# Will this change to a Trainium2 kernel pass its check?

The kernel runs 3 model parts in a row (tinystar, lstm, stablelm) on the 8 cores of one Trainium2 chip. It is written with Tile and Bass and kept as a source tree under src/, which a build step joins into one file. The check builds it, runs it in the instruction-level simulator with the race detector on, and compares the outputs with a reference. The source before the change passes.

## The change

~~~diff
--- a/src/duet.py
+++ b/src/duet.py
@@ -44,8 +44,8 @@
         return piece
     def stored(self, *tensors):
         return lambda s: s.hold(s.dve, s.stated + 1, *tensors)
-    def own_inputs(self, s):
-        project.own_columns(s, self.c, self.ls, s.dve)
+    def own_inputs(self, i):
+        return lambda s: project.own_columns(s, self.c, self.ls, s.dve, i)
     def own_rows(self, *steps):
         def piece(s):
             for i, n in enumerate(steps):
@@ -83,17 +83,17 @@
     def turned_mix(self, half):
         return lambda s: self.decode.turn(s, half)
     def ahead(self):
-        return {0: {FORGET: (self.warm(6),)}, 2: {FORGET: (self.own_rows(1),), IN: (self.first_rows(1),)}, 5: {FORGET: (self.weigh(1),)},
+        return {0: {FORGET: (self.warm(3),)}, 2: {FORGET: (self.own_rows(1),), IN: (self.first_rows(1),)}, 5: {FORGET: (self.weigh(1),)},
                 7: {FORGET: (self.taken(1),), CELL: (self.total(0), self.total(1)), OUT: (self.turned_mix(0), self.turned_mix(1))}}
     def turned(self, s):
         heads.turned(s, self.arena, self.c, self.sl)
     def pieces(self):
         low, high, y0, y1 = (0, 1), (2, 3), list(self.outputs.y0.values()), self.outputs.y1
         return (
-            (self.second_drive, self.pump(2), self.drive(1, low), self.turn(6)),
-            (self.drive(1, high), self.own_inputs, self.pump(2), self.drive(2, low), self.own_rows(0), self.first_rows(0), self.warm(3, 7), self.decode.prepare,
+            (self.second_drive, self.pump(2), self.warm(4), self.turn(9)),
+            (self.own_inputs(0), self.pump(2), self.drive(1, low + high), self.own_rows(0), self.first_rows(0), self.drive(2, low), self.decode.prepare,
              self.turn(3), self.stored(y0[0])),
-            (self.pump(3), self.drive(2, high), self.drive(3, low + high), self.warm(4, 7), self.turn(3)),
+            (self.pump(3), self.drive(2, high), self.drive(3, low + high), self.warm(4, 7), self.own_inputs(1), self.fold(1), self.own_inputs(2)),
             (self.pump(2), self.turned, self.fold(2), self.qkv(0), self.qkv(1), self.rotate, self.stored(y0[1])),
             (self.own_columns, self.pump(2), self.queries, self.scores(0), self.pump(1), self.rows(0), self.new_scores, self.scores(1), self.weigh(0),
              self.rows(1)),
@@ -110,7 +110,8 @@
         mixes = [lambda h=h: self.exchange.gather(sl.mixall[h][:].rearrange("p r u b -> p r (u b)"), sl.mixt[h][:].rearrange("p u b -> p (u b)"))
                  for h in range(2)]
         ahead = {2: [lambda: self.exchange.gather(sl.x[:], ls.first[:])], 7: mixes}
-        behind = (first(0), first(1) + store(0), [], first(2) + store(1), first(3, 0), first(4) + store(2, 3), first(5) + store(4),
+        inputs = lambda i: [lambda: start.send_inputs(ls, self.exchange, i)]
+        behind = (inputs(1) + first(0), inputs(2) + first(1) + store(0), [], first(2) + store(1), first(3, 0), first(4) + store(2, 3), first(5) + store(4),
                   self.rows_sent(1) + store(5) + [lambda i=i: out.store_rows(i, act=True) for i in range(2)])
         return [(ahead.get(n, []), b) for n, b in enumerate(behind)]
     def rows_sent(self, *pairs):
@@ -118,13 +119,12 @@
     def run(self, outputs):
         self.outputs = outputs
         lanes, arena, c, ls, sl, ahead = self.lanes, self.arena, self.c, self.ls, self.sl, self.ahead()
-        start.send_inputs(ls, self.exchange)
+        start.send_inputs(ls, self.exchange, 0)
         with Section(lanes, "start_state") as s:
             start.start_state(s, arena, c, ls)
             for n in (1, 2):
                 heads.shift(s, arena, c, sl, n, 1 + n)
             c.table(s, Act.Exp)
-            heads.fold(s, sl, 1)
         for n, (pieces, sends) in enumerate(zip(self.pieces(), self.sends())):
             steps.run(lanes, arena, c, ls, n, self.stream, self.exchange, pieces, sends, ahead.get(n, {}))
             if n == 2:
--- a/src/lstm/cell.py
+++ b/src/lstm/cell.py
@@ -1,5 +1,5 @@
 from src.common.types import P, Act, Alu
-from src.lstm.config import CELL, FORGET, FT, IN, KT, OUT, SEQS
+from src.lstm.config import CELL, FORGET, FT, IN, KT, OUT, SEQS, sent
 PAIR = (0, 1, 0, 2)
 ORDER = (FORGET, IN, CELL, OUT)
 def gate(arena, i, t, q):
@@ -21,7 +21,7 @@
                 last = nc.tensor.matmul(out, lhsT=p.w_in[:, k, q * P:(q + 1) * P], rhs=p.inputs(2 * i + t, k), start=i > 0 and q == IN and k == 0,
                                         stop=False, skip_group_check=True)
     s.pe.mark(last)
-    s.done(s.pe, p.w_in, *(p.xt[min(2 * i + t, 1)] for t in steps), arena.pairs[PAIR[i]])
+    s.done(s.pe, p.w_in, *(p.xt[sent(2 * i + t)[0]] for t in steps), arena.pairs[PAIR[i]])
 def back(s, arena, p, i, t, q, state):
     for k in range(KT):
         last = s.lanes.nc.tensor.matmul(gate(arena, i, t, q), lhsT=p.w_back[:, k, q * P:(q + 1) * P], rhs=state[:, k, :],
--- a/src/lstm/config.py
+++ b/src/lstm/config.py
@@ -3,5 +3,10 @@
 FT = 6
 FIRST_I, PER = 32, 12
 IN, FORGET, CELL, OUT = range(4)
-AHEAD = (1, STEPS - 1)
+AHEAD = (2, 4, 2)
+def sent(n):
+    i = 0
+    while n >= AHEAD[i]:
+        n, i = n - AHEAD[i], i + 1
+    return i, n
 
--- a/src/lstm/plan.py
+++ b/src/lstm/plan.py
@@ -1,10 +1,10 @@
 from src.common.types import BF16, F32, P
 from src.common.norm import STATS
-from src.lstm.config import AHEAD, FT, HID, KT, PER, SEQS, STEPS
+from src.lstm.config import AHEAD, FT, HID, KT, PER, SEQS, STEPS, sent
 class Plan:
     def inputs(self, n, k):
-        src = self.xt[0] if n == 0 else self.xt[1]
-        return src[:].rearrange("p r (n f b) -> p n f r b", f=FT, b=PER)[:, max(n - 1, 0), k]
+        i, at = sent(n)
+        return self.xt[i][:].rearrange("p r (n f b) -> p n f r b", f=FT, b=PER)[:, at, k]
     def __init__(self, arena):
         early = arena.region("act", skip=3072)
         self.xt = [early.take(f"ls_xt{i}", [P, 8, n * FT * PER], BF16) for i, n in enumerate(AHEAD)]
@@ -12,7 +12,11 @@
         self.state = [act.take(f"ls_state{i}", [P, KT, SEQS], BF16) for i in range(STEPS)]
         h0t = act.at
         self.h0t = act.take("ls_h0t", [P, KT, SEQS], BF16)
-        self.xown = arena.place("ls_xown", [P, STEPS, SEQS], BF16, h0t)
+        at = h0t
+        self.xown = []
+        for i, n in enumerate(AHEAD):
+            self.xown.append(arena.place(f"ls_xown{i}", [P, n, SEQS], BF16, at))
+            at += n * SEQS * 2
         act = arena.region("act", skip=36 * 1024)
         self.send = [act.take(f"ls_send{i}", [P, SEQS], BF16) for i in range(2)]
         self.cell = [act.take(f"ls_cell{i}", [P, SEQS], F32) for i in range(2)]
--- a/src/lstm/project.py
+++ b/src/lstm/project.py
@@ -2,27 +2,30 @@
 from src.common import moves
 from src.common.norm import beside, features
 from src.common.types import P
-from src.lstm.config import AHEAD, FT, KT, PER, SEQS
+from src.lstm.config import FT, KT, PER, SEQS, sent
 FIRST = (slice(0, SEQS), slice(SEQS, P))
-def own_columns(s, c, p, lane):
+def own_columns(s, c, p, lane, i):
     copy = s.lanes.nc.scalar.copy if lane is s.act else s.lanes.nc.vector.tensor_copy
-    for i, n in enumerate(AHEAD):
-        src = p.xt[i][:].rearrange("p r (n f b) -> p n f r b", f=FT, b=PER)[:, :, bass.ds(c.pid % FT, 1)]
-        out = p.xown[:, i:i + n, :].rearrange("p n (f r b) -> p n f r b", f=1, r=8)
-        lane.mark(copy(out, src))
-    lane.mark(copy(p.natural[:].rearrange("p (b r) -> p r b", r=8), c.ident[0:SEQS, 0:SEQS].rearrange("p (r b) -> p r b", r=8)))
-    s.give(p.xown.name, lane)
-    s.hand(lane, p.xown, p.natural)
-    s.done(lane, c.ident, *p.xt)
+    src = p.xt[i][:].rearrange("p r (n f b) -> p n f r b", f=FT, b=PER)[:, :, bass.ds(c.pid % FT, 1)]
+    out = p.xown[i][:].rearrange("p n (f r b) -> p n f r b", f=1, r=8)
+    lane.mark(copy(out, src))
+    s.give(p.xown[i].name, lane)
+    s.hand(lane, p.xown[i])
+    s.done(lane, p.xt[i])
+    if i == 0:
+        lane.mark(copy(p.natural[:].rearrange("p (b r) -> p r b", r=8), c.ident[0:SEQS, 0:SEQS].rearrange("p (r b) -> p r b", r=8)))
+        s.hand(lane, p.natural)
+        s.done(lane, c.ident)
 def rows(s, arena, c, p, n, bank, lane):
     nc, (y1, t) = s.lanes.nc, p.rows(n)
     ps = arena.bank(bank)[0:SEQS, 0:P]
-    s.claim(s.pe, bank, p.xown.name)
+    i, at = sent(n)
+    s.claim(s.pe, bank, p.xown[i].name)
     for k in range(KT):
         nc.tensor.matmul(ps, lhsT=p.state[n][:, k, :], rhs=p.w_own[:, k, :], start=k == 0, stop=False)
-    nc.tensor.matmul(ps, lhsT=p.xown[:, n, :], rhs=c.ident[:], start=False, stop=False)
+    nc.tensor.matmul(ps, lhsT=p.xown[i][:, at, :], rhs=c.ident[:], start=False, stop=False)
     k = s.pe.mark(nc.tensor.matmul(ps, lhsT=c.ones[:, 0:SEQS], rhs=p.b_out[:], start=False, stop=True))
-    s.done(s.pe, p.w_own, p.state[n], p.xown, p.b_out, c.ident, c.ones, arena.pairs[bank // 2])
+    s.done(s.pe, p.w_own, p.state[n], p.xown[i], p.b_out, c.ident, c.ones, arena.pairs[bank // 2])
     k = moves.copy_after(s, lane, y1[:, t, :], ps, (s.pe, k))
     s.give(bank, lane, k)
     s.give(("rows", n), lane, k)
--- a/src/lstm/start.py
+++ b/src/lstm/start.py
@@ -15,11 +15,9 @@
     for lane, _ in ready:
         s.done(lane, p.y0)
     s.done(s.pe, p.y0, c.ident, arena.pairs[3])
-def send_inputs(p, exchange):
-    first = 0
-    for xt, n in zip(p.xt, AHEAD):
-        exchange.gather(xt[:], p.xsend[:, first:first + n].rearrange("p n f b -> p (n f b)"))
-        first += n
+def send_inputs(p, exchange, i):
+    first, n = sum(AHEAD[:i]), AHEAD[i]
+    exchange.gather(p.xt[i][:], p.xsend[:, first:first + n].rearrange("p n f b -> p (n f b)"))
 def start_state(s, arena, c, p):
     nc = s.lanes.nc
     ps = arena.bank16(4)
--- a/src/schedule.py
+++ b/src/schedule.py
@@ -6,7 +6,7 @@
 from src.duet import Duet, Early
 from src.outputs import Outputs
 from src.lstm import load as lstm_load
-from src.lstm.config import STEPS
+from src.lstm.config import AHEAD, STEPS
 from src.lstm.plan import Plan as LstmPlan
 from src.stablelm import load as stablelm_load
 from src.stablelm.keys import Keys
@@ -14,7 +14,7 @@
 from src.tinystar import layers as tinystar
 from src.tinystar import load as tinystar_load
 from src.tinystar.plan import Plan as TinystarPlan
-SENDS = 2 + 2 * 2 + 2 + STEPS + 6 + 1 + STEPS // 2 + 1 + 2 + 2 + 1
+SENDS = 2 + 2 * 2 + len(AHEAD) + STEPS + 6 + 1 + STEPS // 2 + 1 + 2 + 2 + 1
 DMAS = RING + 5
 def all_loads(ins, c, ts, ls, sl):
     first, second = tinystar_load.loads(ins, ts, 0), tinystar_load.loads(ins, ts, 1)
~~~

## Review

The diff splits the gathers of inputs into three (AHEAD 2, 4, 2) and moves own_inputs, the fold and the sends in src/duet.py. This look reads that file from the first line: which step pieces stand there, and what do the moved pieces call?

~~~text
$ cat -n src/duet.py | sed -n '1,80p'
1	from src.common import norm
2	from src.common.order import Section
3	from src.common.types import Act
4	from src.common.warm import warm
5	from src.lstm import cell, project, start, steps
6	from src.lstm.config import CELL, FORGET, IN, OUT
7	from src.stablelm import attend, heads, load, output
8	class Early:
9	    def __init__(self, lanes, arena, c, ls, sl, keys, ins, vectors):
10	        self.arena, self.c, self.ls, self.sl, self.keys, self.ins, self.lane = arena, c, ls, sl, keys, ins, vectors
11	    def vectors(self, s):
12	        load.small(s, self.ins, self.sl, self.lane)
13	    def columns(self, s):
14	        load.columns(s, self.arena, self.c, self.sl, 4)
15	    def hidden(self, s):
16	        self.keys.turn(s, 20)
17	    def wait(self, s):
18	        heads.shift(s, self.arena, self.c, self.sl, 0, 4)
19	        heads.fold(s, self.sl, 0)
20	    def hand_over(self, s, ready):
21	        start.turned(s, self.arena, self.c, self.ls, ready)
22	class Duet:
23	    def __init__(self, lanes, arena, c, ls, sl, keys, stream, exchange):
24	        self.lanes, self.arena, self.c, self.ls, self.sl, self.stream, self.exchange = lanes, arena, c, ls, sl, stream, exchange
25	        self.keys, self.decode, self.own = keys, attend.Decode(lanes.nc, arena, c, sl), lanes.dma()
26	    def turn(self, n):
27	        return lambda s: self.keys.turn(s, n)
28	    def pump(self, n, behind=False):
29	        def piece(s):
30	            if behind:
31	                s.sp.wait(s.dve, s.dve.n)
32	            self.stream.pump(s, n, 2)
33	        return piece
34	    def drive(self, i, quarters, step=(0, 1)):
35	        return lambda s: cell.drive(s, self.arena, self.ls, i, quarters, step)
36	    def second_drive(self, s):
37	        self.drive(0, range(4), (1,))(s)
38	    def fold(self, n):
39	        return lambda s: heads.fold(s, self.sl, n)
40	    def warm(self, n, bank=5):
41	        def piece(s):
42	            warm(s, self.arena, bank, self.c.ident[:], self.ls.w_back[:, 0, :], n)
43	            s.done(s.pe, self.c.ident)
44	        return piece
45	    def stored(self, *tensors):
46	        return lambda s: s.hold(s.dve, s.stated + 1, *tensors)
47	    def own_inputs(self, s):
48	        project.own_columns(s, self.c, self.ls, s.dve)
49	    def own_rows(self, *steps):
50	        def piece(s):
51	            for i, n in enumerate(steps):
52	                project.rows(s, self.arena, self.c, self.ls, n, 7 - i % 2, s.dve if i % 2 else s.act)
53	        return piece
54	    def first_rows(self, n):
55	        return lambda s: project.first_rows(s, self.arena, self.ls, n, 6)
56	    def own_columns(self, s):
57	        load.own_input(s, self.c, self.sl, self.own)
58	    def qkv(self, part):
59	        return lambda s: heads.project(s, self.arena, self.c, self.sl, part)
60	    def rotate(self, s):
61	        heads.rotate(s, self.sl)
62	    def queries(self, s):
63	        heads.spread(s, self.arena, self.c, self.sl, self.decode)
64	    def new_scores(self, s):
65	        heads.new_scores(s, self.arena, self.sl)
66	    def scores(self, g):
67	        return lambda s: self.decode.scores(s, g)
68	    def rows(self, *groups):
69	        return lambda s: self.decode.rows(s, *groups)
70	    def weigh(self, g):
71	        return lambda s: self.decode.weigh(s, g)
72	    def spread(self, g):
73	        return lambda s: self.decode.spread(s, g)
74	    def mixed(self, g):
75	        return lambda s: self.decode.mix(s, g)
76	    def taken(self, half):
77	        def piece(s):
78	            self.decode.take(s, 2 * half)
79	            self.decode.take(s, 2 * half + 1)
80	        return piece
~~~

Lines 34-37 and 47-55 call cell.drive, project.own_columns, project.rows and project.first_rows; the diff changes the first three. The rest of the file holds ahead, pieces, sends and run, which the second, third and fourth hunks change: in which order do the pieces and the sends stand?

~~~text
$ cat -n src/duet.py | sed -n '81,155p'
81	    def total(self, half):
82	        return lambda s: self.decode.total(s, half)
83	    def turned_mix(self, half):
84	        return lambda s: self.decode.turn(s, half)
85	    def ahead(self):
86	        return {0: {FORGET: (self.warm(6),)}, 2: {FORGET: (self.own_rows(1),), IN: (self.first_rows(1),)}, 5: {FORGET: (self.weigh(1),)},
87	                7: {FORGET: (self.taken(1),), CELL: (self.total(0), self.total(1)), OUT: (self.turned_mix(0), self.turned_mix(1))}}
88	    def turned(self, s):
89	        heads.turned(s, self.arena, self.c, self.sl)
90	    def pieces(self):
91	        low, high, y0, y1 = (0, 1), (2, 3), list(self.outputs.y0.values()), self.outputs.y1
92	        return (
93	            (self.second_drive, self.pump(2), self.drive(1, low), self.turn(6)),
94	            (self.drive(1, high), self.own_inputs, self.pump(2), self.drive(2, low), self.own_rows(0), self.first_rows(0), self.warm(3, 7), self.decode.prepare,
95	             self.turn(3), self.stored(y0[0])),
96	            (self.pump(3), self.drive(2, high), self.drive(3, low + high), self.warm(4, 7), self.turn(3)),
97	            (self.pump(2), self.turned, self.fold(2), self.qkv(0), self.qkv(1), self.rotate, self.stored(y0[1])),
98	            (self.own_columns, self.pump(2), self.queries, self.scores(0), self.pump(1), self.rows(0), self.new_scores, self.scores(1), self.weigh(0),
99	             self.rows(1)),
100	            (self.pump(2), self.scores(2), self.scores(3), self.rows(2), self.spread(0), self.rows(3), self.weigh(2), self.qkv(2), self.mixed(0), self.weigh(3),
101	             self.spread(1), self.stored(*y0[2:4])),
102	            (self.pump(3), self.mixed(1), self.spread(2), self.own_rows(3), self.spread(3), self.mixed(2), self.taken(0), self.decode.new_share, self.mixed(3),
103	             self.stored(y0[4])),
104	            (self.own_rows(2, 4, 5, 6), self.stored(y0[5], y1[0])),
105	        )
106	    def sends(self):
107	        ls, sl, out = self.ls, self.sl, self.outputs
108	        first = lambda n, *rows: [lambda: self.exchange.to_first(*(out.rows(ls, i) for i in rows), kept=[out.tokens(ls, n)])]
109	        store = lambda *ns: [lambda: out.store_tokens(*ns)]
110	        mixes = [lambda h=h: self.exchange.gather(sl.mixall[h][:].rearrange("p r u b -> p r (u b)"), sl.mixt[h][:].rearrange("p u b -> p (u b)"))
111	                 for h in range(2)]
112	        ahead = {2: [lambda: self.exchange.gather(sl.x[:], ls.first[:])], 7: mixes}
113	        behind = (first(0), first(1) + store(0), [], first(2) + store(1), first(3, 0), first(4) + store(2, 3), first(5) + store(4),
114	                  self.rows_sent(1) + store(5) + [lambda i=i: out.store_rows(i, act=True) for i in range(2)])
115	        return [(ahead.get(n, []), b) for n, b in enumerate(behind)]
116	    def rows_sent(self, *pairs):
117	        return [lambda: self.exchange.to_first(*(self.outputs.rows(self.ls, i) for i in pairs))]
118	    def run(self, outputs):
119	        self.outputs = outputs
120	        lanes, arena, c, ls, sl, ahead = self.lanes, self.arena, self.c, self.ls, self.sl, self.ahead()
121	        start.send_inputs(ls, self.exchange)
122	        with Section(lanes, "start_state") as s:
123	            start.start_state(s, arena, c, ls)
124	            for n in (1, 2):
125	                heads.shift(s, arena, c, sl, n, 1 + n)
126	            c.table(s, Act.Exp)
127	            heads.fold(s, sl, 1)
128	        for n, (pieces, sends) in enumerate(zip(self.pieces(), self.sends())):
129	            steps.run(lanes, arena, c, ls, n, self.stream, self.exchange, pieces, sends, ahead.get(n, {}))
130	            if n == 2:
131	                with Section(lanes, "statistics") as s:
132	                    heads.statistics(s, sl)
133	                norm.power(lanes, c, sl, self.exchange.cc.last_trigger)
134	                with Section(lanes, "centre") as s:
135	                    heads.centre(s, sl)
136	        for half in range(2):
137	            output.run(lanes, arena, sl, half)
138	        with Section(lanes, "rows") as s:
139	            self.own_rows(7)(s)
140	        rows = [outputs.rows(ls, *at) for at in ((2,), (3, 0), (3, 1))]
141	        last = [(sl.y2all[half][part], sl.y2[half][part], lambda r, half=half, part=part: sl.y2all[half][part, r, :], range(8))
142	                for half, part in enumerate((slice(0, 64), slice(64, 128)))]
143	        self.exchange.to_first(*rows[:2], *last, rows[2], settle=ls.y0[:])
144	        for at in ((2,), (3, 0), (3, 1)):
145	            outputs.store_rows(*at)
146	        for half in range(2):
147	            outputs.store_last(sl.y2all[half], half)
~~~

Lines 92-104 and 112-127 of src/duet.py show piece and send order: the changed code sends part 0 before start_state, part 1 behind step 0 and part 2 behind step 1, while step 1 has drive(2, low). This look reads steps.run, called at line 129: where do sends, ahead work and pieces stand in one step?

~~~text
$ cat -n src/lstm/steps.py | sed -n '1,80p'
1	from src.common.order import Section
2	from src.lstm import cell
3	def run(lanes, arena, c, p, n, stream, exchange, pieces, sends, ahead):
4	    i, t = divmod(n, 2)
5	    with Section(lanes, f"step{n}") as s:
6	        s.early(s.pe, arena.pairs[cell.PAIR[i]])
7	        s.early(s.act, p.gate, p.prod, arena.pairs[cell.PAIR[i]])
8	        s.early(s.dve, p.gate, p.prod, *p.cell, p.send[t])
9	        state = p.state[n - 1] if n else p.h0t
10	        if n == 0:
11	            for q in cell.ORDER:
12	                cell.back(s, arena, p, 0, 0, q, state)
13	        def add(q):
14	            for piece in ahead.get(q, ()):
15	                piece(s)
16	            if n == 0:
17	                cell.drive(s, arena, p, 0, (q,), (0,))
18	                return s.pe.n
19	            return s.pe.mark(cell.back(s, arena, p, i, t, q, state))
20	        cell.advance(s, arena, p, i, t, add)
21	        s.give(p.w_back.name, s.pe)
22	        s.done(s.pe, p.w_back, state, arena.pairs[cell.PAIR[i]])
23	        s.stated = s.dve.n - 1
24	        stream.behind(s, s.dve, s.stated)
25	        for piece in pieces:
26	            piece(s)
27	    for send in sends[0]:
28	        send()
29	    exchange.gather(p.state[n][:], p.send[t][:])
30	    for send in sends[1]:
31	        send()
~~~

Lines 47-55 of src/duet.py call project, and section objects come from src.common.order by line 2. This look reads that file: what do claim, give, hand, done and hold each do, and does a name given in one section reach another?

~~~text
$ cat -n src/common/order.py | sed -n '1,80p'
1	class Lane:
2	    def __init__(self, engine, sem):
3	        self.engine, self.sem, self.n, self.seen = engine, sem, 0, {}
4	    def mark(self, inst, by=1):
5	        inst.then_inc(self.sem, by)
6	        self.n += by
7	        return self.n
8	    def wait(self, other, n):
9	        if n > self.seen.get(other, 0):
10	            self.engine.wait_ge(other.sem, n)
11	            self.seen[other] = n
12	    def wait_self(self):
13	        self.wait(self, self.n)
14	class Lanes:
15	    def __init__(self, tc, dmas):
16	        nc = tc.nc
17	        self.tc, self.nc = tc, nc
18	        self.spare = [tc.alloc_semaphore(f"dma{i}") for i in range(dmas)]
19	        self.pe = Lane(nc.tensor, tc.alloc_semaphore("lane_pe"))
20	        self.act = Lane(nc.scalar, tc.alloc_semaphore("lane_act"))
21	        self.dve = Lane(nc.vector, tc.alloc_semaphore("lane_dve"))
22	        self.pool = Lane(nc.gpsimd, tc.alloc_semaphore("lane_pool"))
23	        self.sp = Lane(nc.sync, None)
24	        self.dmas = []
25	    def dma(self):
26	        lane = Lane(None, self.spare.pop(0))
27	        self.dmas.append(lane)
28	        return lane
29	class Section:
30	    def __init__(self, lanes, name):
31	        self.lanes, self.name, self.keys, self.credits, self.arrivals = lanes, name, {}, {}, {}
32	        self.ends, self.hands, self.banks, self.started = {}, [], {}, []
33	        self.pe, self.act, self.dve, self.pool, self.sp = lanes.pe, lanes.act, lanes.dve, lanes.pool, lanes.sp
34	    def _all(self):
35	        return [self.pe, self.act, self.dve, self.pool, self.sp, *self.lanes.dmas]
36	    def __enter__(self):
37	        for lane in self._all():
38	            lane.n, lane.seen = 0, {}
39	        self.guard = self.lanes.tc.tile_critical(name=self.name, done=self.keys)
40	        self.guard.__enter__()
41	        return self
42	    def done(self, lane, *tensors):
43	        self.banks.update({(lane, t.name): (lane.n, t) for t in tensors if t.name.startswith("banks")})
44	        self.ends.setdefault(lane, {}).update((t.name, t) for t in tensors if not t.name.startswith("banks"))
45	    def hand(self, lane, *tensors, skip=0):
46	        self.hands.append((lane, lane.n + skip, tensors))
47	    def alone(self, c, lane, *tensors):
48	        self.hand(lane, *tensors)
49	        lane.mark(lane.engine.copy(c.spark[:], c.minus_half[:]) if lane is self.act else lane.engine.engine_nop())
50	    def hold(self, lane, n, *tensors):
51	        self.hands.append((lane, n, tensors))
52	        self.early(self.sp, *tensors)
53	    def early(self, lane, *tensors):
54	        lane.engine.clobber_nop([lane.engine.lower_ap(t[:]) for t in tensors])
55	    def give(self, what, lane, n=None):
56	        self.credits.setdefault(what, []).append((lane, lane.n if n is None else n))
57	    def claim(self, lane, *what):
58	        for one in what:
59	            for other, n in self.credits.pop(one, ()):
60	                lane.wait(other, n)
61	    def arrived(self, lane, tensor):
62	        for dma, n in self.arrivals.get(tensor.name, ()):
63	            lane.wait(dma, n)
64	    def load(self, lane, out, in_, *tensors, engine=None, run=None):
65	        cap = {"max_dma_last_dim": run} if run else {}
66	        n = lane.mark((engine or self.lanes.nc.sync).dma_start(out=out, in_=in_, **cap), 16)
67	        if tensors:
68	            self.done(lane, *tensors)
69	        return n
70	    def __exit__(self, *args):
71	        if args[0] is None:
72	            for (lane, _), (n, bank) in self.banks.items():
73	                self.keys.setdefault((lane.sem, n), []).append(bank[:])
74	            for lane, n, tensors in self.hands:
75	                self.keys.setdefault((lane.sem, min(n, lane.n)), []).extend(t[:] for t in tensors)
76	            for lane in self._all():
77	                if lane.n:
78	                    self.keys.setdefault((lane.sem, lane.n), []).extend(t[:] for t in self.ends.get(lane, {}).values())
79	        return self.guard.__exit__(*args)
~~~

src/common/order.py lines 42-63 and 70-79: claim pops credits of its own Section, and each hand is a release key capped at the lane's final count. src/lstm/steps.py lines 20-31: pieces follow advance, sends follow the section. Now src/lstm/cell.py: what does drive claim before writing its banks, and what does it assume of the quarters?

~~~text
$ cat -n src/lstm/cell.py | sed -n '1,80p'
1	from src.common.types import P, Act, Alu
2	from src.lstm.config import CELL, FORGET, FT, IN, KT, OUT, SEQS
3	PAIR = (0, 1, 0, 2)
4	ORDER = (FORGET, IN, CELL, OUT)
5	def gate(arena, i, t, q):
6	    bank = t if q in (FORGET, CELL) else 1 - t
7	    return arena.bank(2 * PAIR[i] + bank)[:, q * SEQS:(q + 1) * SEQS]
8	def inner(q):
9	    return 1.0 if q == CELL else 0.5
10	def fold(s, p):
11	    both = p.w_in[:, 0:2, :]
12	    s.dve.mark(s.lanes.nc.vector.tensor_tensor(both, both, p.w_in[:, FT:KT, :], Alu.add))
13	    s.hand(s.dve, p.w_in)
14	def drive(s, arena, p, i, quarters, steps=(0, 1)):
15	    nc = s.lanes.nc
16	    s.claim(s.pe, ("gates", PAIR[i]))
17	    for q in quarters:
18	        for t in steps:
19	            out = gate(arena, i, t, q)
20	            for k in range(FT):
21	                last = nc.tensor.matmul(out, lhsT=p.w_in[:, k, q * P:(q + 1) * P], rhs=p.inputs(2 * i + t, k), start=i > 0 and q == IN and k == 0,
22	                                        stop=False, skip_group_check=True)
23	    s.pe.mark(last)
24	    s.done(s.pe, p.w_in, *(p.xt[min(2 * i + t, 1)] for t in steps), arena.pairs[PAIR[i]])
25	def back(s, arena, p, i, t, q, state):
26	    for k in range(KT):
27	        last = s.lanes.nc.tensor.matmul(gate(arena, i, t, q), lhsT=p.w_back[:, k, q * P:(q + 1) * P], rhs=state[:, k, :],
28	                                        start=i + t == 0 and q in (FORGET, IN) and k == 0, stop=k == KT - 1, skip_group_check=True)
29	    return last
30	def advance(s, arena, p, i, t, add):
31	    nc = s.lanes.nc
32	    old, new = p.cell[t], p.cell[1 - t]
33	    over = {CELL: FORGET, OUT: IN}
34	    read = {}
35	    for q in ORDER:
36	        if q in over:
37	            s.pe.wait(s.act, read[over[q]])
38	        s.act.wait(s.pe, add(q))
39	        read[q] = s.act.mark(nc.scalar.activation(p.gate[:, q, :], gate(arena, i, t, q), Act.Tanh, bias=p.b_gate[:, q:q + 1], scale=inner(q)))
40	        if q == IN:
41	            s.dve.wait(s.act, read[FORGET])
42	            s.dve.mark(nc.vector.scalar_tensor_tensor(p.prod[:, 1, :], p.gate[:, FORGET, :], 1.0, old[:], Alu.add, Alu.mult))
43	        if q == CELL:
44	            s.dve.wait(s.act, read[q])
45	            s.dve.mark(nc.vector.scalar_tensor_tensor(p.prod[:, 0, :], p.gate[:, IN, :], 1.0, p.gate[:, q, :], Alu.add, Alu.mult))
46	            s.dve.wait_self()
47	            summed = s.dve.mark(nc.vector.tensor_tensor(p.prod[:, 1, :], p.prod[:, 0, :], p.prod[:, 1, :], Alu.add))
48	    s.give(("gates", PAIR[i]), s.act)
49	    s.done(s.act, arena.pairs[PAIR[i]])
50	    s.act.wait(s.dve, summed)
51	    n = s.act.mark(nc.scalar.activation(p.prod[:, 0, :], p.prod[:, 1, :], Act.Tanh, scale=0.5))
52	    s.dve.wait(s.act, read[OUT])
53	    s.dve.mark(nc.vector.tensor_scalar(p.gate[:, OUT, :], p.gate[:, OUT, :], 0.5, 0.5, Alu.mult, Alu.add))
54	    s.dve.wait_self()
55	    s.dve.mark(nc.vector.tensor_scalar(new[:], p.prod[:, 1, :], 0.5, None, Alu.mult))
56	    s.dve.wait(s.act, n)
57	    s.hand(s.act, p.gate, p.prod)
58	    s.done(s.act, p.b_gate)
59	    s.dve.mark(nc.vector.tensor_tensor(p.send[t][:], p.gate[:, OUT, :], p.prod[:, 0, :], Alu.mult))
60	    s.hand(s.dve, p.send[t])
61	    s.dve.mark(nc.vector.engine_nop())
62	    s.hand(s.dve, p.gate, p.prod, *p.cell)
~~~

The diff places three tiles ls_xown0 to ls_xown2 from the address of ls_h0t. This look reads the whole plan in src/lstm/plan.py: which other tiles are placed on those bytes?

~~~text
$ cat -n src/lstm/plan.py | sed -n '1,60p'
1	from src.common.types import BF16, F32, P
2	from src.common.norm import STATS
3	from src.lstm.config import AHEAD, FT, HID, KT, PER, SEQS, STEPS
4	class Plan:
5	    def inputs(self, n, k):
6	        src = self.xt[0] if n == 0 else self.xt[1]
7	        return src[:].rearrange("p r (n f b) -> p n f r b", f=FT, b=PER)[:, max(n - 1, 0), k]
8	    def __init__(self, arena):
9	        early = arena.region("act", skip=3072)
10	        self.xt = [early.take(f"ls_xt{i}", [P, 8, n * FT * PER], BF16) for i, n in enumerate(AHEAD)]
11	        act = arena.region("act", skip=12 * 1024)
12	        self.state = [act.take(f"ls_state{i}", [P, KT, SEQS], BF16) for i in range(STEPS)]
13	        h0t = act.at
14	        self.h0t = act.take("ls_h0t", [P, KT, SEQS], BF16)
15	        self.xown = arena.place("ls_xown", [P, STEPS, SEQS], BF16, h0t)
16	        act = arena.region("act", skip=36 * 1024)
17	        self.send = [act.take(f"ls_send{i}", [P, SEQS], BF16) for i in range(2)]
18	        self.cell = [act.take(f"ls_cell{i}", [P, SEQS], F32) for i in range(2)]
19	        self.gate = act.take("ls_gate", [P, 4, SEQS], F32)
20	        self.prod = act.take("ls_prod", [P, 2, SEQS], F32)
21	        self.xsend = act.take("ls_xsend", [P, STEPS, FT, PER], BF16)
22	        self.y1 = [act.take(f"ls_y1{i}", [SEQS, 2, P], BF16) for i in range(3)] + [act.take(f"ls_y13{i}", [SEQS, 1, P], BF16) for i in range(2)]
23	        self.y0 = arena.region("act", skip=46080).take("y0", [P, FT * P], BF16)
24	        const = arena.region("const", skip=11 * 1024)
25	        self.w_own = const.take("ls_w_own", [P, KT, P], BF16)
26	        self.b_out = const.take("ls_b_out", [P, P], BF16)
27	        self.b_in = const.take("ls_b_in", [4, P], BF16)
28	        self.b_gate = const.take("ls_b_gate", [P, 4], F32)
29	        self.natural = const.take("ls_natural", [SEQS, SEQS], BF16)
30	        raw = arena.region("raw")
31	        self.w_in = raw.take("ls_w_in", [P, KT, 4 * P], BF16)
32	        self.w_back = raw.take("ls_w_back", [P, KT, 4 * P], BF16)
33	        keys = arena.region("keys", skip=60 * 1024 + P)
34	        self.h0 = [keys.take(f"ls_h0{i}", [SEQS, HID // 2], BF16) for i in range(2)]
35	        late = arena.region("ring", skip=62 * 1024)
36	        self.c0 = late.take("ls_c0", [SEQS, P], BF16)
37	        self.first = late.take("ls_first", [P, P // 2 + STATS], F32)
38	    def rows(self, n):
39	        return (self.y1[n // 2], n % 2) if n < STEPS - 2 else (self.y1[n - 3], 0)
~~~

The changed pieces turn(9), fold(1), warm, the constant AHEAD and the tile fields xown, xt, natural and xsend may have other readers or hidden assumptions on order. This look lists them over src: where are they defined and used?

~~~text
$ grep -rnE '\bxown|\bxt\b|natural|xsend|AHEAD|def (fold|shift|turn|turned|warm|prepare|statistics|place|region|take|gather|first_rows)\b|SENDS|squares' src
src/duet.py:26:    def turn(self, n):
src/duet.py:38:    def fold(self, n):
src/duet.py:40:    def warm(self, n, bank=5):
src/duet.py:54:    def first_rows(self, n):
src/duet.py:88:    def turned(self, s):
src/tinystar/ffn.py:41:def statistics(s, arena, c, p, rhs):
src/tinystar/attend.py:67:    def turn(self, g, unit):
src/schedule.py:17:SENDS = 2 + 2 * 2 + 2 + STEPS + 6 + 1 + STEPS // 2 + 1 + 2 + 2 + 1
src/schedule.py:47:    buffers = [*(t[:] for t in (*ts.kvall, *ts.htx, ts.partx, *ls.xt, *ls.state, sl.x, *sl.mixall, *sl.y2all)), *outputs.buffers()]
src/schedule.py:48:    with Exchange(tc, SENDS, buffers) as exchange:
src/common/norm.py:28:def turn(s, c, bank, ps, tiles, ready):
src/common/warm.py:1:def warm(s, arena, bank, lhs, rhs, n):
src/common/moves.py:2:def turn(s, c, out, tiles, rows=slice(0, P)):
src/common/arena.py:15:    def take(self, name, shape, dtype):
src/common/arena.py:29:    def place(self, name, shape, dtype, at):
src/common/arena.py:31:    def region(self, name, skip=0):
src/common/stream.py:27:    def take(self):
src/common/exchange.py:17:    def gather(self, every, mine, pattern="R p f -> S p R f", hold=False):
src/lstm/config.py:6:AHEAD = (1, STEPS - 1)
src/lstm/start.py:4:from src.lstm.config import AHEAD, FIRST_I, KT, PER, SEQS
src/lstm/start.py:5:def turned(s, arena, c, p, ready):
src/lstm/start.py:6:    out = p.xsend[:].rearrange("p s f b -> p f s b")
src/lstm/start.py:13:        s.hand(lane, p.xsend)
src/lstm/start.py:20:    for xt, n in zip(p.xt, AHEAD):
src/lstm/start.py:21:        exchange.gather(xt[:], p.xsend[:, first:first + n].rearrange("p n f b -> p (n f b)"))
src/lstm/start.py:28:    natural = lambda t: t.rearrange("p (k b r) -> p k r b", r=8, b=PER)
src/lstm/start.py:29:    moves.copy_after(s, s.dve, by_core(p.h0t[:]), natural(ps[:, 0:KT * SEQS]), (s.pe, n))
src/lstm/start.py:34:    moves.copy_after(s, s.act, by_core(p.cell[0][:].unsqueeze(1)), natural(ps[:, 0:SEQS]), (s.pe, n))
src/lstm/project.py:5:from src.lstm.config import AHEAD, FT, KT, PER, SEQS
src/lstm/project.py:9:    for i, n in enumerate(AHEAD):
src/lstm/project.py:10:        src = p.xt[i][:].rearrange("p r (n f b) -> p n f r b", f=FT, b=PER)[:, :, bass.ds(c.pid % FT, 1)]
src/lstm/project.py:11:        out = p.xown[:, i:i + n, :].rearrange("p n (f r b) -> p n f r b", f=1, r=8)
src/lstm/project.py:13:    lane.mark(copy(p.natural[:].rearrange("p (b r) -> p r b", r=8), c.ident[0:SEQS, 0:SEQS].rearrange("p (r b) -> p r b", r=8)))
src/lstm/project.py:14:    s.give(p.xown.name, lane)
src/lstm/project.py:15:    s.hand(lane, p.xown, p.natural)
src/lstm/project.py:16:    s.done(lane, c.ident, *p.xt)
src/lstm/project.py:20:    s.claim(s.pe, bank, p.xown.name)
src/lstm/project.py:23:    nc.tensor.matmul(ps, lhsT=p.xown[:, n, :], rhs=c.ident[:], start=False, stop=False)
src/lstm/project.py:25:    s.done(s.pe, p.w_own, p.state[n], p.xown, p.b_out, c.ident, c.ones, arena.pairs[bank // 2])
src/lstm/project.py:31:def first_rows(s, arena, p, n, bank):
(63 lines in all)
~~~

src/lstm/cell.py line 16 claims gate credits. Hazards so far: xown bytes over h0t; queue order of three gathers; gate banks and warm banks; and the changed give in own_columns, which now precedes the natural copy. src/lstm/project.py: who reads p.natural, and which wait covers it?

~~~text
$ cat -n src/lstm/project.py | sed -n '1,50p'
1	import concourse.bass as bass
2	from src.common import moves
3	from src.common.norm import beside, features
4	from src.common.types import P
5	from src.lstm.config import AHEAD, FT, KT, PER, SEQS
6	FIRST = (slice(0, SEQS), slice(SEQS, P))
7	def own_columns(s, c, p, lane):
8	    copy = s.lanes.nc.scalar.copy if lane is s.act else s.lanes.nc.vector.tensor_copy
9	    for i, n in enumerate(AHEAD):
10	        src = p.xt[i][:].rearrange("p r (n f b) -> p n f r b", f=FT, b=PER)[:, :, bass.ds(c.pid % FT, 1)]
11	        out = p.xown[:, i:i + n, :].rearrange("p n (f r b) -> p n f r b", f=1, r=8)
12	        lane.mark(copy(out, src))
13	    lane.mark(copy(p.natural[:].rearrange("p (b r) -> p r b", r=8), c.ident[0:SEQS, 0:SEQS].rearrange("p (r b) -> p r b", r=8)))
14	    s.give(p.xown.name, lane)
15	    s.hand(lane, p.xown, p.natural)
16	    s.done(lane, c.ident, *p.xt)
17	def rows(s, arena, c, p, n, bank, lane):
18	    nc, (y1, t) = s.lanes.nc, p.rows(n)
19	    ps = arena.bank(bank)[0:SEQS, 0:P]
20	    s.claim(s.pe, bank, p.xown.name)
21	    for k in range(KT):
22	        nc.tensor.matmul(ps, lhsT=p.state[n][:, k, :], rhs=p.w_own[:, k, :], start=k == 0, stop=False)
23	    nc.tensor.matmul(ps, lhsT=p.xown[:, n, :], rhs=c.ident[:], start=False, stop=False)
24	    k = s.pe.mark(nc.tensor.matmul(ps, lhsT=c.ones[:, 0:SEQS], rhs=p.b_out[:], start=False, stop=True))
25	    s.done(s.pe, p.w_own, p.state[n], p.xown, p.b_out, c.ident, c.ones, arena.pairs[bank // 2])
26	    k = moves.copy_after(s, lane, y1[:, t, :], ps, (s.pe, k))
27	    s.give(bank, lane, k)
28	    s.give(("rows", n), lane, k)
29	    s.hand(lane, y1)
30	    s.done(lane, arena.pairs[bank // 2])
31	def first_rows(s, arena, p, n, bank):
32	    nc, part = s.lanes.nc, FIRST[n]
33	    ps = arena.bank(bank)[part, 0:P]
34	    s.claim(s.pe, bank, ("rows", n))
35	    n = s.pe.mark(nc.tensor.matmul(ps, lhsT=p.natural[:, 0:part.stop - part.start], rhs=p.y1[0][:, n, :], start=True, stop=True))
36	    out = p.first[part, :]
37	    s.give(bank, s.dve, moves.copy_after(s, s.dve, features(out), ps, (s.pe, n)))
38	    s.dve.wait_self()
39	    s.dve.mark(nc.vector.bn_stats(beside(out), features(out)))
40	    s.hand(s.pe, p.y1[0])
41	    s.done(s.pe, p.natural, arena.pairs[bank // 2])
42	    s.hand(s.dve, p.first)
43	    s.done(s.dve, arena.pairs[bank // 2])
~~~

src/lstm/project.py lines 31-41: first_rows reads p.natural on PE after claiming its bank and ("rows", n), whose credit is an Act one in own_rows(0); the changed give stands before the natural copy. Next, src/stablelm/heads.py: what does the moved fold(1) write, and who reads it before step 3?

~~~text
$ cat -n src/stablelm/heads.py | sed -n '1,75p'
1	from src.common import moves, norm
2	from src.common.types import Act, P, Alu, Axis
3	from src.stablelm.config import BATCH, E, EPS, GROUPS, HEADS, KT, OWN, PER, ROT
4	TURNED = (range(0, 5), range(5, 8))
5	def statistics(s, p):
6	    norm.finish_stats(s, p, EPS, p.x, norm.beside(p.x[:]))
7	def centre(s, p):
8	    out, x = p.xn[:].rearrange("p (r n) -> p r n", n=P), norm.features(p.x[:])
9	    ready = [norm.centre(s, out[:, 4 * h:4 * h + 4], x[:, 4 * h:4 * h + 4], p) for h in range(2)]
10	    s.done(s.dve, p.mv, p.rstd, p.xn, p.x)
11	    return max(ready)
12	def turned(s, arena, c, p):
13	    for h, lane in enumerate((s.dve, s.act)):
14	        tiles = TURNED[h]
15	        s.claim(s.pe, 6 + h)
16	        n = moves.turn(s, c, arena.bank16(6 + h), [p.xn[:, k * P:(k + 1) * P] for k in tiles])
17	        out = p.ht[:, tiles[0]:tiles[-1] + 1, :].rearrange("p k b -> p (k b)")
18	        moves.copy_after(s, lane, out, arena.bank16(6 + h)[:, 0:len(tiles) * P], (s.pe, n))
19	        s.give(6 + h, lane)
20	        s.give(("ht", h), lane)
21	        s.done(lane, p.ht, arena.pairs[3])
22	    s.done(s.pe, p.xn, c.ident, arena.pairs[3])
23	def shift(s, arena, c, p, n, bank):
24	    nc, w = s.lanes.nc, p.w[n]
25	    ps = arena.bank(bank)[:, 0:2]
26	    s.claim(s.pe, bank)
27	    s.arrived(s.pe, w)
28	    for h in range(2):
29	        for k in range(KT):
30	            last = nc.tensor.matmul(ps[:, h:h + 1], lhsT=w[:, k, h * P:(h + 1) * P], rhs=p.shift[:, k:k + 1], start=k + h == 0, stop=k + h == KT,
31	                                    skip_group_check=True)
32	    s.give(w.name, s.pe, s.pe.mark(last))
33	    s.dve.wait(s.pe, s.pe.n)
34	    col = p.shifted[:, 2 * n:2 * n + 2]
35	    s.give(bank, s.dve, moves.copy(s, s.dve, col, ps))
36	    s.dve.wait_self()
37	    for h in range(2):
38	        out = p.bias[:, n * OWN + h * P:n * OWN + (h + 1) * P]
39	        s.dve.mark(nc.vector.scalar_tensor_tensor(out, c.ident[:], col[:, h:h + 1], out, Alu.mult, Alu.add))
40	    s.done(s.pe, w, p.shift, arena.pairs[bank // 2])
41	    s.done(s.dve, p.bias, p.shifted, c.ident, arena.pairs[bank // 2])
42	def fold(s, p, n):
43	    nc, w = s.lanes.nc, p.w[n]
44	    s.claim(s.act, w.name)
45	    for k in range(KT // 2):
46	        s.dve.wait(s.act, s.act.mark(nc.scalar.activation(w[:, k, :], w[:, k, :], Act.Identity, scale=p.gain[:, k:k + 1])))
47	        high = p.gain[:, KT // 2 + k:KT // 2 + k + 1]
48	        s.dve.mark(nc.vector.scalar_tensor_tensor(w[:, k, :], w[:, KT // 2 + k, :], high, w[:, k, :], Alu.mult, Alu.add))
49	    for lane in (s.act, s.dve):
50	        s.done(lane, w, p.gain)
51	def project(s, arena, c, p, n):
52	    nc = s.lanes.nc
53	    bank, cols = 6 + n % 2, slice(n * OWN, (n + 1) * OWN)
54	    s.claim(s.pe, bank)
55	    ps = arena.bank(bank)[:, 0:OWN]
56	    for h in range(2):
57	        s.claim(s.pe, ("ht", h))
58	        for k in TURNED[h]:
59	            nc.tensor.matmul(ps, lhsT=p.ht[:, k, :], rhs=p.w[n][:, k, :], start=k == 0, stop=False)
60	    k = s.pe.mark(nc.tensor.matmul(ps, lhsT=c.ones[:, 0:P], rhs=p.bias[:, cols], start=False, stop=True))
61	    s.give(p.w[n].name, s.pe, k)
62	    lane = s.dve if n % 2 else s.act
63	    s.give(bank, lane, moves.copy_after(s, lane, p.qkv[:, cols], ps, (s.pe, k)))
64	    s.give("qkv", lane)
65	    s.hand(s.pe, p.ht)
66	    s.done(s.pe, p.w[n], p.bias, c.ones, arena.pairs[3])
67	    s.done(lane, p.qkv, arena.pairs[3])
68	def rotate(s, p):
69	    nc = s.lanes.nc
70	    x = p.qkv[:, 0:2 * OWN].rearrange("p (h t r) -> p h t r", h=2 * HEADS, r=ROT)[:, :, 0:2, :]
71	    a, b = (p.rot[:, i, :].rearrange("p (h t r) -> p h t r", t=2, r=ROT) for i in range(2))
72	    s.claim(s.dve, "qkv")
73	    s.dve.wait_self()
74	    s.dve.mark(nc.vector.tensor_tensor(a, x, p.cs[:, 0:2, :].unsqueeze(1).to_broadcast([P, 2 * HEADS, 2, ROT]), Alu.mult))
75	    for t in range(2):
~~~

src/stablelm/heads.py lines 42-50: fold(1) changes sl.w[1] on Act and DVE, and project reads it at line 59, which src/duet.py line 97 places in step 3. Now src/common/stream.py, run by pump(2) behind own_inputs(0): does a pump make PE or Act wait for DVE?

~~~text
$ cat -n src/common/stream.py | sed -n '1,60p'
1	RING = 10
2	RUN, LONG = 512, 1536
3	PAUSE = 600
4	def split(out, in_, n):
5	    return [(out[:, i:i + n], in_[:, i:i + n]) for i in range(0, out.shape[1], n)]
6	class Load:
7	    def __init__(self, tensor, *copies, run=None):
8	        self.tensor, self.copies, self.names, self.run = tensor, copies, [tensor.name], run
9	    def over(self, *tensors):
10	        self.names += [t.name for t in tensors]
11	        return self
12	class Slots:
13	    def __init__(self, tensors):
14	        self.tensors, self.put, self.got = tensors, 0, 0
15	    def free(self, s, *tensors):
16	        s.hand(s.pe, *tensors)
17	        for t in tensors:
18	            s.give(t.name, s.pe)
19	    def load(self, view, run=RUN):
20	        self.put += 1
21	        t = self.tensors[(self.put - 1) % len(self.tensors)]
22	        return Load(t, *split(t[:], view, 1 if run == RUN else 2), run=run)
23	    def halves(self, low, high, run=RUN):
24	        load, n = self.load(low), 1 if run == RUN else 2
25	        half = load.tensor.shape[0] // 2
26	        return Load(load.tensor, *split(load.tensor[0:half], low, n), *split(load.tensor[half:], high, n), run=run)
27	    def take(self):
28	        self.got += 1
29	        return self.tensors[(self.got - 1) % len(self.tensors)]
30	class Stream:
31	    def __init__(self, lanes):
32	        self.lanes = lanes
33	        self.rings = [lanes.dma() for i in range(RING)]
34	        self.loads, self.sent = [], 0
35	    def add(self, loads):
36	        self.loads += loads
37	    def behind(self, s, lane, n):
38	        s.sp.wait(lane, n)
39	        self.lanes.nc.sync.nop(cycle_cnt=PAUSE)
40	    def pump(self, s, n=1, depth=RING):
41	        for load in self.loads[self.sent:self.sent + n]:
42	            lane = self.rings[self.sent % RING]
43	            s.sp.wait(lane, lane.n)
44	            if len(s.started) >= depth:
45	                s.sp.wait(*s.started[-depth])
46	            s.claim(s.sp, *load.names)
47	            for out, in_ in load.copies:
48	                s.load(lane, out, in_, run=load.run)
49	            s.hand(lane, load.tensor)
50	            s.arrivals.setdefault(load.tensor.name, []).append((lane, lane.n))
51	            s.started.append((lane, lane.n))
52	            self.sent += 1
~~~

The Act credit that first_rows claims comes from moves.copy_after at src/lstm/project.py line 26. This look reads src/common/moves.py: does that Act copy itself wait for DVE, so that the PE read of p.natural would still stand behind its write?

~~~text
$ cat -n src/common/moves.py | sed -n '1,40p'
1	from src.common.types import P
2	def turn(s, c, out, tiles, rows=slice(0, P)):
3	    n, at = rows.stop - rows.start, 0
4	    for t in tiles:
5	        cols = t.shape[-1]
6	        last = s.lanes.nc.tensor.transpose(out[0:cols, at:at + n], t, c.ident[rows, rows])
7	        at += n
8	    return s.pe.mark(last)
9	def copy(s, lane, out, in_):
10	    nc = s.lanes.nc
11	    return lane.mark((nc.scalar.copy if lane is s.act else nc.vector.tensor_copy)(out, in_))
12	def copy_after(s, lane, out, in_, *counts):
13	    for other, n in counts:
14	        lane.wait(other, n)
15	    return copy(s, lane, out, in_)
~~~

src/schedule.py line 48 builds Exchange with SENDS, which the diff raises by the third gather. This look reads src/common/exchange.py: how is a gather issued, and what does it wait for?

~~~text
$ cat -n src/common/exchange.py | sed -n '1,70p'
1	from concourse import mybir
2	from concourse.replica_groups import get_cc_xor_peer_info
3	from src.common.types import CORES, GROUPS
4	NODE = 128
5	class Exchange:
6	    def __init__(self, tc, sems, buffers):
7	        self.tc, self.used = tc, 0
8	        self.open = tc.collective(replica_groups=GROUPS, shared_outs=buffers, sems=sems)
9	    def __enter__(self):
10	        self.cc = self.open.__enter__()
11	        self.own = self.cc.sems[-1]
12	        return self
13	    def __exit__(self, *args):
14	        if args[0] is None:
15	            assert self.used + 1 == len(self.cc.sems), f"{self.used} sends"
16	        return self.open.__exit__(*args)
17	    def gather(self, every, mine, pattern="R p f -> S p R f", hold=False):
18	        sem = self.cc.sems[self.used]
19	        self.used += 1
20	        inc = self.cc.remote_dma_broadcast_einops(every, mine, remote_sem=sem, repeat=pattern)
21	        self.cc.wait_inc(sem, inc, acquire=[every], block_collective=hold)
22	    def to_peer(self, other, mine):
23	        sem = self.cc.sems[self.used]
24	        self.used += 1
25	        for arm in self.tc.SwitchCoreId([mybir.EngineType.Pool], n=NODE):
26	            peer = get_cc_xor_peer_info(arm.logical, 2)
27	            self.cc.remote_dma(other, mine, remote_sem=sem, pid=peer.peer_pid, routing_id=peer.peer_routing_id, dma_engine_mask=peer.peer_dma_mask)
28	        self.cc.wait_inc(sem, get_cc_xor_peer_info(0, 2).peer_dma_mask.bit_count(), acquire=[other])
29	    def to_first(self, *sends, kept=(), settle=None):
30	        sends = (*kept, *sends)
31	        sems = self.cc.sems[self.used:self.used + len(sends)]
32	        self.used += len(sends)
33	        peers = [get_cc_xor_peer_info(r, r) for r in range(CORES)]
34	        for arm in self.tc.SwitchCoreId([mybir.EngineType.Pool], n=NODE):
35	            r = arm.logical % CORES
36	            peer = get_cc_xor_peer_info(arm.logical, r)
37	            for sem, (every, mine, slot, cores) in zip(sems, sends):
38	                if r in cores:
39	                    own = self.own if any(mine is other[1] for other in kept) else None
40	                    self.cc.remote_dma(slot(r), mine, remote_sem=sem, pid=peer.peer_pid, routing_id=peer.peer_routing_id,
41	                                       dma_engine_mask=peer.peer_dma_mask, local_sem=own)
42	                if r == 0:
43	                    self.cc.wait_inc(sem, sum(peers[q].peer_dma_mask.bit_count() for q in cores), acquire=[every])
44	            if settle is not None:
45	                self.cc.wait_inc(self.own, peer.peer_dma_mask.bit_count(), acquire_for_writing=[settle], block_collective=True)
~~~

src/common/stream.py lines 43-46 put pump waits on sp, and src/common/moves.py lines 12-15 wait just on passed counts, here PE's. src/common/exchange.py lines 17-21 issue each gather in order with its own semaphore. Unread: arena.place, keys.turn, the semaphore limit. What does the check of the changed kernel print?

## Verdict

1. The change splits the input gathers and xown in three, puts own_inputs(0) first in step 1 and parts 1 and 2 in step 2, and delays drive(1, low) and fold(1).
2. Before: own_columns marks the p.natural copy, then gives p.xown.name (project.py lines 13-14). The PE claim in rows (line 20) thereby waits past the natural copy, before first_rows reads p.natural (line 35).
3. Now xown[0] is marked n and given at n; natural follows at n+1 with no give. own_rows(0) makes PE wait for DVE n. The rows credit claimed by first_rows (line 34) is Act's: own_rows(0) uses s.act (duet.py line 52), and copy_after waits for PE (moves.py lines 12-15). drive(1) claims gates pair 1, uncredited in step 1 (order.py lines 57-60; cell.py line 48); pump waits on sp. Nothing on those lines makes PE or Act wait for n+1. The hand releases natural to later sections, not within step 1. This hazard should fire.
4. Gate banks: drive(2, low) still claims pair 0's Act credit (cell.py line 16); IN still starts first. This hazard is closed.
5. fold(1) lands in step 2, before qkv in step 3. Closed for order by duet.py line 97.
6. Gathers: parts 1 and 2 are issued behind steps 0 and 1, ahead of the first readers' sections. SENDS matches the third. The semaphore limit remains open, likely harmless.
7. xown starts at h0t as before and keeps the same total; arena.place was not read, so overlap tracking stays open, likely sound.
8. Step 3 weighs most: a data race on ls_natural.

Forecast: data race.

## The check

~~~text
tile_stack_tinystar_lstm_stablelm.py: 35 modules, 1835 lines
E   concourse.bass_interp.WorkerRaceCondition: Worker process crashed during simulation: 1 (exit code 1), 2 (exit code 1), 3 (exit code 1), 4 (exit code 1), 5 (exit code 1), 6 (exit code 1), 7 (exit code 1), 8 (exit code 1)
E   Worker 1 raised bass_rust.RaceCondition: Single-core race (core 0)
E   READ(timed_kernel/ls_natural_176) without proper synchronization with prior op WRITE(timed_kernel/ls_natural_176) which is DVE instruction #206, but this READ is only synchronized with DVE instructions through #205.
E   Prior Instruction I-3239 : DVE TensorCopy out=[dt.bfloat16@timed_kernel/ls_natural_176_set:[[96, 96], [1, 8], [8, 12]]] in=[dt.bfloat16@timed_kernel/ident_275_set:[[128, 96], [1, 96]]]  update:S[lane_dve]++1 layer=timed_kernel
E   Current Instruction I-3304 :  PE Matmult wait:S[lane_act]>=174 out=[dt.float32@banks67_set:[[1024, 96], [1, 128]]] in=[dt.bfloat16@timed_kernel/ls_y10_166_set:[[256, 96], [1, 128]], dt.bfloat16@timed_kernel/ls_natural_176_set:[[96, 96], [1, 96]]] start_tensor_calc=True stop_tensor_calc=True tile_size=(128, 128) tile_position=(0, 0)  update:S[lane_pe]++1 layer=timed_kernel
E   Prior WRITE AP: PhysicalAccessPattern(ap=[[96, 96], [1, 8], [8, 12]], offset=0, dtype=dt.bfloat16, dynamic_ap_info=None, memref='timed_kernel/ls_natural_176', memsetref='timed_kernel/ls_natural_176_set', shape_register=None, bass_ap=None)
E   Current READ AP: PhysicalAccessPattern(ap=[[96, 96], [1, 96]], offset=0, dtype=dt.bfloat16, dynamic_ap_info=None, memref='timed_kernel/ls_natural_176', memsetref='timed_kernel/ls_natural_176_set', shape_register=None, bass_ap=None)
E   Shadow view of prior WRITE:1234
E   Shadow view of current READ:1282
E   Prior Instruction Traceback:
E     File "test_sim_stack_tinystar_lstm_stablelm.py", line 1161, in test_tile_stack_tinystar_lstm_stablelm
E       _rtest()
E     File "test_sim_stack_tinystar_lstm_stablelm.py", line 867, in test_tile_stack_tinystar_lstm_stablelm
E       _ret = tile_stack_tinystar_lstm_stablelm_kernel(tc, ins, outs)
E     File "src/main.py:10, in tile_stack_tinystar_lstm_stablelm_kernel
E       schedule__run(tc, ins, outs)
E     File "src/schedule.py:50, in schedule__run
E       duet__Duet(lanes, arena, c, ls, sl, keys, stream, exchange).run(outputs)
E     File "src/duet.py:129, in run
E       lstm_steps__run(lanes, arena, c, ls, n, self.stream, self.exchange, pieces, sends, ahead.get(n, {}))
E     File "src/lstm/steps.py:26, in lstm_steps__run
E       piece(s)
E     File "src/duet.py:48, in <lambda>
E       return lambda s: lstm_project__own_columns(s, self.c, self.ls, s.dve, i)
E     File "src/lstm/project.py:16, in lstm_project__own_columns
E       lane.mark(copy(p.natural[:].rearrange("p (b r) -> p r b", r=8), c.ident[0:lstm_config__SEQS, 0:lstm_config__SEQS].rearrange("p (r b) -> p r b", r=8)))
E   Current Instruction Traceback:
E     File "test_sim_stack_tinystar_lstm_stablelm.py", line 1161, in test_tile_stack_tinystar_lstm_stablelm
E       _rtest()
E     File "test_sim_stack_tinystar_lstm_stablelm.py", line 867, in test_tile_stack_tinystar_lstm_stablelm
E       _ret = tile_stack_tinystar_lstm_stablelm_kernel(tc, ins, outs)
E     File "src/main.py:10, in tile_stack_tinystar_lstm_stablelm_kernel
E       schedule__run(tc, ins, outs)
E     File "src/schedule.py:50, in schedule__run
E       duet__Duet(lanes, arena, c, ls, sl, keys, stream, exchange).run(outputs)
E     File "src/duet.py:129, in run
E       lstm_steps__run(lanes, arena, c, ls, n, self.stream, self.exchange, pieces, sends, ahead.get(n, {}))
E     File "src/lstm/steps.py:26, in lstm_steps__run
E       piece(s)
E     File "src/duet.py:55, in <lambda>
...
E     File "src/lstm/project.py:38, in lstm_project__first_rows
E       n = s.pe.mark(nc.tensor.matmul(ps, lhsT=p.natural[:, 0:part.stop - part.start], rhs=p.y1[0][:, n, :], start=True, stop=True))
E   caused by RuntimeError: in instruction I-3304: OpDebugInfo(OpDebugInfoData { op_name: None, tensorizer_id: None, filename: Some("tile_stack_tinystar_lstm_stablelm.py"), lineno: Some(440), bass_funcname: Some("lstm_project__first_rows"), kernel_name: Some("test_tile_stack_tinystar_lstm_stablelm:timed_kernel"), 
E   (The other workers' errors are in this exception's `raised`, and on stderr.)
1 failed
~~~

## Finding the cause

The check printed a race on ls_natural: the PE read is synchronized through DVE #205 and the write is DVE #206. The diff's own_columns and project.py lines in the traceback already decide it. Does the natural copy put before the xown copy and its give let the kernel pass?

The race detector names the PE Matmult of first_rows reading ls_natural, synchronized with DVE through instruction #205, while the DVE copy that writes ls_natural is #206. The changed own_columns in src/lstm/project.py marks the copy into p.xown[i], gives p.xown[i].name at that count and, for i == 0, copies p.natural afterwards. In step 1 own_rows(0) claims xown[0], so PE waits for the xown copy and not for the next mark. first_rows claims its bank and ("rows", n), and the printed matmul waits just on lane_act. Before the change the give stood after the natural copy, so the xown claim of rows covered both writes. The moved give, ahead of the block under "if i == 0", set it off.

~~~diff
--- a/src/lstm/project.py
+++ b/src/lstm/project.py
@@ -6,16 +6,16 @@
 FIRST = (slice(0, SEQS), slice(SEQS, P))
 def own_columns(s, c, p, lane, i):
     copy = s.lanes.nc.scalar.copy if lane is s.act else s.lanes.nc.vector.tensor_copy
+    if i == 0:
+        lane.mark(copy(p.natural[:].rearrange("p (b r) -> p r b", r=8), c.ident[0:SEQS, 0:SEQS].rearrange("p (r b) -> p r b", r=8)))
+        s.hand(lane, p.natural)
+        s.done(lane, c.ident)
     src = p.xt[i][:].rearrange("p r (n f b) -> p n f r b", f=FT, b=PER)[:, :, bass.ds(c.pid % FT, 1)]
     out = p.xown[i][:].rearrange("p n (f r b) -> p n f r b", f=1, r=8)
     lane.mark(copy(out, src))
     s.give(p.xown[i].name, lane)
     s.hand(lane, p.xown[i])
     s.done(lane, p.xt[i])
-    if i == 0:
-        lane.mark(copy(p.natural[:].rearrange("p (b r) -> p r b", r=8), c.ident[0:SEQS, 0:SEQS].rearrange("p (r b) -> p r b", r=8)))
-        s.hand(lane, p.natural)
-        s.done(lane, c.ident)
 def rows(s, arena, c, p, n, bank, lane):
     nc, (y1, t) = s.lanes.nc, p.rows(n)
     ps = arena.bank(bank)[0:SEQS, 0:P]
~~~

The natural copy comes one DVE mark before the xown[0] copy, so the PE wait on the xown[0] credit covers both, and the ls_natural race should go away. The kernel likely passes, because the checked gate, fold and send orders showed no other missing wait; arena.place and the semaphore limit were not read.

~~~text
tile_stack_tinystar_lstm_stablelm.py: 35 modules, 1835 lines
Relative error of output 0 in the simulator: 4.566e-03
Relative error of output 1 in the simulator: 4.889e-03
Relative error of output 2 in the simulator: 6.002e-03
1 passed
~~~

The fix was run again with one part left out at a time (lines of the changed kernel):
- src/lstm/project.py:9: needed; without it: E   concourse.bass_interp.WorkerFailure: Worker process crashed during simulation: 1 (exit code 1), 2 (exit code 1), 3 (exit code 1), 4 (exit code 1), 5 (exit code 1), 6 (exit code 1), 7 (exit code 1)
- src/lstm/project.py:15: needed; without it: E   concourse.bass_interp.WorkerRaceCondition: Worker process crashed during simulation: 1 (exit code 1), 2 (exit code 1), 3 (exit code 1), 4 (exit code 1), 5 (exit code 1), 6 (exit code 1), 7 (exit c

## Why

In src/lstm/project.py the changed own_columns gave the credit for xown[0] before marking the DVE copy that writes ls_natural. In step 1, rows claimed that credit, so PE waited only as far as the xown copy, and the rows credit that first_rows claimed came from Act, whose copy waits for PE. The RaceCondition bears this out: the Matmult of first_rows reads ls_natural synchronized with DVE through #205, while the write is #206. The patch moved the natural copy, with its hand and done, ahead of the xown copy and its give, and the check passed. In these runs, the PE read of ls_natural held where its DVE copy was marked no later than the count given under the xown name, and raced where it was marked one count after.

Read before the verdict: src/duet.py:1-80, src/duet.py:81-155, src/lstm/steps.py:1-80, src/common/order.py:1-80, src/lstm/cell.py:1-80, src/lstm/plan.py:1-60, src/lstm/project.py:1-50, src/stablelm/heads.py:1-75, src/common/stream.py:1-60, src/common/moves.py:1-40, src/common/exchange.py:1-70.
